# Will this change to a Trainium2 kernel pass its check?

The kernel runs 3 model parts in a row (starcoder3, gmlpb, pe) on the 8 cores of one Trainium2 chip. It is written with Tile and Bass and kept as a source tree under src/, which a build step joins into one file. The check builds it, runs it in the instruction-level simulator with the race detector on, and compares the outputs with a reference. The source before the change passes.

## The change

~~~diff
--- a/src/gmlp/order.py
+++ b/src/gmlp/order.py
@@ -4,10 +4,12 @@
 from src.star.order import fill
 def run(s):
     ring, big = s.banks.ring(1, 2), s.banks.ring(3, 4)
-    x, ready = s.y0[:64, :512], s.m["y0", 0]
+    x, ready = s.y0[:64, :512], list(s.m["y0", 0])
     for b in (0, 1):
         enter.norm_in(s, b, x, ready)
-        fill(s, 2 if b else 5)
+        fill(s, 2)
+        if b == 0:
+            down.own(s, 0, 64, 80, s.down_ring, s.act)
         enter.turn(s, b, ring)
         enter.project(s, b, big)
         if b == 0:
@@ -23,12 +25,10 @@
         if b == 0:
             plan.load_win1(s, (3,), s.m["gate"])
             plan.load_rest1(s)
-            down.pull(s, 0, 4, 1)
         fill(s, 2)
         out = (s.gX, s.y1)[b]
         ready = [gate.leave(s, b, ring, x, out)]
         if b == 0:
-            down.own(s, 0, 4, 1)
             down.send_rows(s, 0)
             s.sp.wait(win0_over, (s.pe, s.pe.n))
             eplan.load(s, ("w_k",), None)
--- a/src/gmlp/pos.py
+++ b/src/gmlp/pos.py
@@ -9,7 +9,7 @@
             last = pe.e.transpose(half(ps)[:, r * 128 : (r + 1) * 128], s.wpos_raw[:, p, r * 128 : (r + 1) * 128], s.c["ident"])
         done = pe.mark(last)
         reads.append(done)
-        clock.wait(done, s.m["residual_sent"], s.m["h_read"])
+        clock.wait(done, s.m["residual_sent"], s.m["h_read"], s.m["folded", 0])
         out, src = s.posT[b][:, :, p * 128 : (p + 1) * 128], half(ps)[:, :512].rearrange("p (r q) -> p r q", r=4)
         mark = clock.mark(clock.e.copy(out, src) if clock is s.act else clock.e.tensor_copy(out, src))
         ring.give(i, mark)
--- a/src/pe/order.py
+++ b/src/pe/order.py
@@ -10,11 +10,12 @@
     enter.own_columns(s, s.pid["pool"])
     plan.store_y1(s)
     enter.normalise(s, [B(i) for i in (1, 2, 3, 4)])
-    down.pull(s, 1, 0, 5)
+    down.pull(s)
     big, small = B(1, 2), B(3, 4)
     for n in ("w_k", "w_q", "w_v"):
         qkv.evacuate(s, n, qkv.block(s, n, big), big, small)
     qkv.turn_v(s, small)
+    down.send(s, 3)
     sr, tr, mr = B(1, 2), B(3, 4), B(5)
     for u in range(9):
         if u < 6:
@@ -29,20 +30,21 @@
     attend.send(s)
     fill(s, 99)
     s.m["down_over"] = [(s.pe, s.pe.n)]
-    down.own(s, 1, 0, 5)
+    down.own_pulled(s)
     down.send_rows(s, 1)
-    for j in (3, 4, 5):
-        down.send_group2(s, j, s.m["emixall"])
     for t in range(3):
         out.tile(s, t, B(1, 2))
     out.send_stats(s)
-    down.own_block(s, 3, B(0), s.act)
-    down.own_block(s, 4, B(5), s.act)
+    down.send(s, 4)
+    down.own(s, 3, 0, 80, B(0), s.act)
     out.normalise(s, B(3))
-    down.own_block(s, 5, B(0), s.act)
+    down.send(s, 5, after=s.m["eh2"])
+    down.own(s, 4, 0, 80, B(0), s.act)
     down.send_rows(s, 2)
     mlp.up(s, B(1, 2, 3))
     out.send_residual(s)
     mlp.down(s, B(4, 5, 6, 7))
+    down.own(s, 5, 0, 80, B(0), s.act)
+    down.send_rows(s, 3)
     mlp.own(s, B(1, 2))
 
--- a/src/schedule.py
+++ b/src/schedule.py
@@ -50,7 +50,7 @@
 def finish(s, done):
     s.pool.wait(*s.exchange.last, *s.exchange.reads)
     s.pool.mark(s.pool.e.nop())
-    shown = {"all2": s.all2, "out1": s.out1, **{("all0", g): t for g, t in enumerate(s.all0)}}
+    shown = {"all2": s.all2, "out1": s.out1, **{("all0", r): t for r, t in enumerate(s.all0)}}
     for key, t in shown.items():
         count, n = s.m[key]
         done[count.sem, n] = [t[:, :]]
@@ -59,9 +59,9 @@
         done[e.sem, e.n] = []
     done[s.act.sem, s.act.n] = rest + [b[:] for b in s.arena.banks]
 def store(nc, s, outs):
-    for g, (f, n) in enumerate(down.GROUPS):
-        nc.sync.dma_start(out=outs[0][:, f * 512 : (f + n) * 512], in_=s.all0[g][:, :])
-        if g == 0:
+    for r, (f, n) in enumerate(down.ROWS):
+        nc.sync.dma_start(out=outs[0][:, f * 512 : (f + n) * 512], in_=s.all0[r][:, :])
+        if r == 0:
             nc.sync.dma_start(out=outs[1], in_=s.out1[:, :])
     nc.sync.dma_start(out=outs[2], in_=s.all2[:, :])
 
--- a/src/star/down.py
+++ b/src/star/down.py
@@ -3,17 +3,18 @@
 from src.common.plan import region
 from src.star.config import N, CHUNKS, TILES, D
 GROUPS = ((0, 1), (1, 2), (3, 3))
+ROWS = ((0, 1), (1, 2), (3, 2), (5, 1))
 def place(s):
     s.wd = region(s, "B").take("wd", [128, 6, D])
     e = region(s, "E")
     one = e.take("part1", [128, TILES, 1024])
     s.bd80 = region(s, "E").take("bd80", [80, D])
     s.part = [region(s, "E", 10240).take("part0", [128, TILES, 512]), one, e.take("part2", [128, TILES, 1536])]
-    at = 25600
-    s.red = [region(s, "E", at).take("red0", [80, 512]), region(s, "E", at + 1024).take("red1", [80, 1024])]
+    s.red = region(s, "E", 25600).take("red", [80, 1024])
+    s.got0 = region(s, "G", s.xown_byte).take("got0", [80, 8, 512])
+    s.got = region(s, "D").take("got", [80, 8, 1536])
     s.y0 = region(s, "C").take("y0", [80, D])
-    s.got = region(s, "D").take("got", [80, 8, 1536])
-    s.all0 = [s.nc.dram_tensor(f"all0_{g}", [640, 512 * n], s.y0.dtype) for g, (_, n) in enumerate(GROUPS)]
+    s.all0 = [s.nc.dram_tensor(f"all0_{r}", [640, 512 * n], s.y0.dtype) for r, (_, n) in enumerate(ROWS)]
 def load(s, after):
     s.m["bd80"] = s.stream.load(s.bd80, s.ins[N + "b_down"].partition_broadcast(80), after)
     s.m["wd"] = s.stream.slices(s.wd, rows(s.ins[N + "w_down"]), 1)
@@ -35,41 +36,45 @@
         pe.wait(s.m["wd"][k])
         last = pe.e.matmul(ps, lhsT=s.hid[:, k, t * 128 : (t + 1) * 128], rhs=s.wd[:, k, j * 512 : (j + 1) * 512], start=k == 0, stop=k == 5)
     done = pe.mark(last)
-    over = (s.m["mixall_read"], s.m.get("x2b"), s.m.get(("part_read", 0)) if g == 2 else None)
+    over = (s.m["mixall_read"], s.m.get("x2b"), s.m["part_sent", 0] if g == 2 else None)
     clock.wait(done, *over)
     out = s.part[g][:, t, at : at + 512]
     mark = clock.mark(clock.e.copy(out, ps) if clock is s.act else clock.e.tensor_copy(out, ps))
     ring.give(b, mark)
     s.m.setdefault(("partial", g), {})[j, t] = mark
-def signal(s, g, t0, n):
-    s.m["ready", g, t0] = s.exchange.signal(f"rdy{g}_{t0}", [m for (_, t), m in s.m["partial", g].items() if t0 <= t < t0 + n])
-def pull(s, g, t0, n):
-    s.pool.wait(*s.m["mixall_read"], *s.m.get("red_free", []))
-    done, read = s.exchange.pull(f"dn{g}_{t0}", s.red[g][16 * t0 : 16 * (t0 + n)], s.part[g][:, t0 : t0 + n], "R (S p) i f -> S (i p) f", s.m["ready", g, t0])
-    s.m.setdefault(("sum", g), []).append(done)
-    s.m.setdefault(("part_read", g), []).append(read)
-def own(s, g, t0, n):
-    f, w = GROUPS[g]
-    p, js = slice(16 * t0, 16 * (t0 + n)), slice(f * 512, (f + w) * 512)
-    s.dve.wait(s.m["sum", g], s.m["x2b"])
+def signal(s):
+    s.m["ready"] = s.exchange.signal("rdy", list(s.m["partial", 1].values()))
+def pull(s):
+    s.m["sum"], s.m["part_read"] = s.exchange.pull("dn1", s.red, s.part[1], "R (S p) i f -> S (i p) f", s.m["ready"])
+def own_pulled(s):
+    s.dve.wait(s.m["sum"], s.m["x2b"])
     x = s.x2s.rearrange("p R f -> p (R f)")
-    mark = s.dve.mark(s.dve.e.tensor_tensor(s.y0[p, js], s.red[g][p], x[p, js], ALU.add))
-    s.m.setdefault(("y0", g), []).append(mark)
-    s.m.setdefault("red_free", []).append(mark)
-def send_group2(s, j, after):
-    at = slice(512 * (j - 3), 512 * (j - 2))
-    marks = [m for (jj, _), m in s.m["partial", 2].items() if jj == j]
-    s.m["got", j] = s.exchange.scatter(f"dn{j}", s.got[:, :, at], s.part[2][:, :, at], "R (S p) i f -> S (i p) R f", [*marks, after])
-def own_block(s, j, ring, clock):
+    mark = s.dve.mark(s.dve.e.tensor_tensor(s.y0[:, 512:1536], s.red, x[:, 512:1536], ALU.add))
+    s.m["y0", 1] = s.m["y0", 2] = mark
+def send(s, j, t0=0, n=TILES, after=None):
+    g = 2 if j else 0
+    at = slice(512 * (j - 3), 512 * (j - 2)) if j else slice(0, 512)
+    got = s.got if j else s.got0
+    marks = [m for (jj, t), m in s.m["partial", g].items() if jj == j and t0 <= t < t0 + n]
+    if (j, t0) == (0, 0):
+        marks.append(s.exchange.signal("free", [s.m["residual_sent"], *s.m["h_read"]]))
+    mark = s.exchange.scatter(f"dn{j}_{t0}", got[16 * t0 : 16 * (t0 + n), :, at], s.part[g][:, t0 : t0 + n, at], "R (S p) i f -> S (i p) R f", [*marks, after])
+    s.m.setdefault(("got", j), []).append(mark)
+    s.m.setdefault(("part_sent", g), []).append(s.exchange.read)
+def own(s, j, first, last, ring, clock):
     js = slice(j * 512, (j + 1) * 512)
-    res = (s.c["ident"][:80, :80], s.x2s.rearrange("p R f -> p (R f)")[:, js], s.m["x2b"])
-    b, ps, mark = fold(s, s.got[:, :, 512 * (j - 3) : 512 * (j - 2)], 80, s.m["got", j], ring, [res])
+    got = s.got[:, :, 512 * (j - 3) : 512 * (j - 2)] if j else s.got0
+    res = (s.c["ident"][:last, :last], s.x2s.rearrange("p R f -> p (R f)")[:last, js], s.m["x2b"])
+    b, ps, mark = fold(s, got, last, s.m["got", j], ring, [res])
     clock.wait(mark)
-    done = clock.mark(clock.e.copy(s.y0[:, js], ps) if clock is s.act else clock.e.tensor_copy(s.y0[:, js], ps))
+    out, src = s.y0[first:last, js], ps[first:last]
+    done = clock.mark(clock.e.copy(out, src) if clock is s.act else clock.e.tensor_copy(out, src))
     ring.give(b, done)
-    s.m.setdefault(("y0", 2), []).append(done)
-def send_rows(s, g):
-    f, w = GROUPS[g]
-    out = s.all0[g][:, :].rearrange("(i s p) f -> s i p f", s=8, p=16)
-    s.m["all0", g] = s.exchange.to_root(f"y0_{g}", lambda rank: out[rank], s.y0[:, f * 512 : (f + w) * 512], s.m["y0", g])
+    s.m["folded", j] = mark
+    s.m["y0", j] = [*s.m.get(("y0", j), []), done]
+def send_rows(s, r):
+    f, w = ROWS[r]
+    out = s.all0[r][:, :].rearrange("(i s p) f -> s i p f", s=8, p=16)
+    ready = [s.m["y0", j] for j in range(f, f + w)]
+    s.m["all0", r] = s.exchange.to_root(f"y0_{r}", lambda rank: out[rank], s.y0[:, f * 512 : (f + w) * 512], ready)
 
--- a/src/star/order.py
+++ b/src/star/order.py
@@ -91,7 +91,7 @@
     for t in range(5):
         for third, _ in enumerate(out.tile(s, t, wo)):
             next(s.attention, None)
-            if t >= 2 and third == 1:
+            if t in (2, 3) and third == 1:
                 norm2.turn(s, t - 2, s.flip_ring)
         norm2.send_stats(s, t)
         if t:
@@ -100,12 +100,14 @@
     attention_over = [(s.pe, s.pe.n), (s.dve, s.dve.n), (s.act, s.act.n), (s.pool, s.pool.n), *s.m["mix_read"]]
     ring = B(2, 3, 4)
     up.block(s, 0, 0, ring)
-    norm2.turn(s, 3, s.flip_ring)
+    norm2.turn(s, 2, s.flip_ring)
     norm2.normalise(s, 4)
     up.block(s, 0, 1, ring)
+    norm2.turn(s, 3, s.flip_ring)
+    up.block(s, 0, 2, ring)
     norm2.turn(s, 4, s.flip_ring)
     down.send_residual(s)
-    for m in range(2, 6):
+    for m in range(3, 6):
         up.block(s, 0, m, ring)
     down.load(s, [s.m["h2", 4], *s.m["mixall_read"], *(s.m["acc", 1, j] for j in range(3)), s.m["vT", 1], s.m["kv_read", 1]])
     gplan.load_first(s, attention_over)
@@ -116,24 +118,23 @@
         if m == 2:
             for t in range(2):
                 down.partial(s, 0, t, s.down_ring, (s.dve, s.act)[t % 2])
-            down.signal(s, 0, 0, 2)
-        if m == 3:
-            down.pull(s, 0, 0, 2)
+            down.send(s, 0, 0, 2)
     up_over = [(s.pe, s.pe.n), (s.act, s.act.n)]
     for t in (2, 3):
         down.partial(s, 0, t, s.down_ring, (s.dve, s.act)[t % 2])
-    down.signal(s, 0, 2, 2)
-    down.pull(s, 0, 2, 2)
-    gplan.load_second(s, up_over, s.m["sum", 0])
+    down.send(s, 0, 2, 2)
+    gplan.load_second(s, up_over, s.m["got", 0])
     eplan.load_early(s, up_over)
-    down.own(s, 0, 0, 4)
     s.bulk = iter([(0, 4)] + [(j, t) for j in range(1, 6) for t in range(5)])
+    fill(s, 1)
+    down.send(s, 0, 4, 1)
+    down.own(s, 0, 0, 64, s.down_ring, s.act)
 def fill(s, n):
     for _ in range(n):
         j, t = next(s.bulk, (None, None))
         if j is None:
             return
         down.partial(s, j, t, s.down_ring, s.act)
-        if (j, t) in ((0, 4), (2, 4)):
-            down.signal(s, *((0, 4, 1) if j == 0 else (1, 0, 5)))
+        if (j, t) == (2, 4):
+            down.signal(s)
 
~~~

## Review

The diff rewrites transfers in src/star/down.py, makes red one tile and adds got0 in region G at s.xown_byte; part0 in region E and got in region D keep their places. Which lines of src/star/down.py place these tiles, and which waits do partial, pull, own and send_residual carry before the change?

~~~text
$ cat -n src/star/down.py | sed -n '1,80p'
1	from src.common.fold import fold
2	from src.common.kit import ALU, rows
3	from src.common.plan import region
4	from src.star.config import N, CHUNKS, TILES, D
5	GROUPS = ((0, 1), (1, 2), (3, 3))
6	def place(s):
7	    s.wd = region(s, "B").take("wd", [128, 6, D])
8	    e = region(s, "E")
9	    one = e.take("part1", [128, TILES, 1024])
10	    s.bd80 = region(s, "E").take("bd80", [80, D])
11	    s.part = [region(s, "E", 10240).take("part0", [128, TILES, 512]), one, e.take("part2", [128, TILES, 1536])]
12	    at = 25600
13	    s.red = [region(s, "E", at).take("red0", [80, 512]), region(s, "E", at + 1024).take("red1", [80, 1024])]
14	    s.y0 = region(s, "C").take("y0", [80, D])
15	    s.got = region(s, "D").take("got", [80, 8, 1536])
16	    s.all0 = [s.nc.dram_tensor(f"all0_{g}", [640, 512 * n], s.y0.dtype) for g, (_, n) in enumerate(GROUPS)]
17	def load(s, after):
18	    s.m["bd80"] = s.stream.load(s.bd80, s.ins[N + "b_down"].partition_broadcast(80), after)
19	    s.m["wd"] = s.stream.slices(s.wd, rows(s.ins[N + "w_down"]), 1)
20	def send_residual(s):
21	    s.m["x2s"] = s.exchange.scatter("x2", s.x2s, s.x2, "R (S p) i f -> S (i p) R f", [s.m["x2", t] for t in range(TILES)])
22	    s.m["residual_sent"] = s.exchange.read
23	def add_bias(s):
24	    x = s.x2s.rearrange("p R f -> p (R f)")
25	    s.dve.wait(s.m["x2s"], s.m["bd80"])
26	    s.m["x2b"] = s.dve.mark(s.dve.e.tensor_tensor(x, x, s.bd80, ALU.add))
27	def partial(s, j, t, ring, clock):
28	    pe = s.pe
29	    g = next(i for i, (f, n) in enumerate(GROUPS) if f <= j < f + n)
30	    at = 512 * (j - GROUPS[g][0])
31	    c = next(i for i, (f, n) in enumerate(CHUNKS) if f <= t < f + n)
32	    b, ps = ring.take(pe)
33	    pe.wait(s.m["hid", c])
34	    for k in range(6):
35	        pe.wait(s.m["wd"][k])
36	        last = pe.e.matmul(ps, lhsT=s.hid[:, k, t * 128 : (t + 1) * 128], rhs=s.wd[:, k, j * 512 : (j + 1) * 512], start=k == 0, stop=k == 5)
37	    done = pe.mark(last)
38	    over = (s.m["mixall_read"], s.m.get("x2b"), s.m.get(("part_read", 0)) if g == 2 else None)
39	    clock.wait(done, *over)
40	    out = s.part[g][:, t, at : at + 512]
41	    mark = clock.mark(clock.e.copy(out, ps) if clock is s.act else clock.e.tensor_copy(out, ps))
42	    ring.give(b, mark)
43	    s.m.setdefault(("partial", g), {})[j, t] = mark
44	def signal(s, g, t0, n):
45	    s.m["ready", g, t0] = s.exchange.signal(f"rdy{g}_{t0}", [m for (_, t), m in s.m["partial", g].items() if t0 <= t < t0 + n])
46	def pull(s, g, t0, n):
47	    s.pool.wait(*s.m["mixall_read"], *s.m.get("red_free", []))
48	    done, read = s.exchange.pull(f"dn{g}_{t0}", s.red[g][16 * t0 : 16 * (t0 + n)], s.part[g][:, t0 : t0 + n], "R (S p) i f -> S (i p) f", s.m["ready", g, t0])
49	    s.m.setdefault(("sum", g), []).append(done)
50	    s.m.setdefault(("part_read", g), []).append(read)
51	def own(s, g, t0, n):
52	    f, w = GROUPS[g]
53	    p, js = slice(16 * t0, 16 * (t0 + n)), slice(f * 512, (f + w) * 512)
54	    s.dve.wait(s.m["sum", g], s.m["x2b"])
55	    x = s.x2s.rearrange("p R f -> p (R f)")
56	    mark = s.dve.mark(s.dve.e.tensor_tensor(s.y0[p, js], s.red[g][p], x[p, js], ALU.add))
57	    s.m.setdefault(("y0", g), []).append(mark)
58	    s.m.setdefault("red_free", []).append(mark)
59	def send_group2(s, j, after):
60	    at = slice(512 * (j - 3), 512 * (j - 2))
61	    marks = [m for (jj, _), m in s.m["partial", 2].items() if jj == j]
62	    s.m["got", j] = s.exchange.scatter(f"dn{j}", s.got[:, :, at], s.part[2][:, :, at], "R (S p) i f -> S (i p) R f", [*marks, after])
63	def own_block(s, j, ring, clock):
64	    js = slice(j * 512, (j + 1) * 512)
65	    res = (s.c["ident"][:80, :80], s.x2s.rearrange("p R f -> p (R f)")[:, js], s.m["x2b"])
66	    b, ps, mark = fold(s, s.got[:, :, 512 * (j - 3) : 512 * (j - 2)], 80, s.m["got", j], ring, [res])
67	    clock.wait(mark)
68	    done = clock.mark(clock.e.copy(s.y0[:, js], ps) if clock is s.act else clock.e.tensor_copy(s.y0[:, js], ps))
69	    ring.give(b, done)
70	    s.m.setdefault(("y0", 2), []).append(done)
71	def send_rows(s, g):
72	    f, w = GROUPS[g]
73	    out = s.all0[g][:, :].rearrange("(i s p) f -> s i p f", s=8, p=16)
74	    s.m["all0", g] = s.exchange.to_root(f"y0_{g}", lambda rank: out[rank], s.y0[:, f * 512 : (f + w) * 512], s.m["y0", g])
~~~

The lines place part0 and red at fixed offsets in region E and got in D; partial waits for mixall_read and x2b, and send_residual stores residual_sent. The order hunk moves norm2.turn and replaces pull by scatter. In which order does src/star/order.py issue turns, send_residual, add_bias and the partials, and on which rings?

~~~text
$ cat -n src/star/order.py | sed -n '60,139p'
60	    for j in (1, 2):
61	        for part in qkv.block(s, 1, j, accs):
62	            next(units)
63	        qkv.evacuate(s, 1, j, *part, accs)
64	        qkv.rotate(s, 1, j, s.flip_ring)
65	    qkv.receive_kv(s, 1)
66	    qkv.rotate(s, 1, None, s.flip_ring)
67	    qkv.turn_v(s, (3, 4), s.flip_ring)
68	    s.attention = units
69	def _small_loads(s):
70	    raw = Count(s.tc, "tables_raw")
71	    for t, n in ((s.ga, "g_a"), (s.ba, "b_a")):
72	        raw.add(s.act.e.dma_start(out=t, in_=s.ins[N + n].rearrange("(p k) -> p k", p=128)), 16)
73	    for t, n in zip(s.raw_tables, ("cos", "sin")):
74	        s.m["tables_raw"] = raw.add(s.act.e.dma_start(out=t, in_=s.ins[N + n].rearrange("(p t) w -> p t w", p=128)), 16)
75	def _units(s):
76	    for u in range(18):
77	        if u < 15:
78	            attend.scores(s, u, s.score_ring)
79	            attend.soften(s, u, s.score_ring)
80	        if u >= 3 and u % 3 == 2:
81	            attend.product(s, (u - 5) // 3 + 0, s.mix_ring)
82	            attend.send(s, (u - 5) // 3)
83	        if 2 <= u < 17:
84	            attend.turn(s, u - 2, s.flip_ring)
85	        yield
86	def back(s):
87	    B = s.banks.ring
88	    wo = B(0, 1)
89	    for _ in range(5):
90	        next(s.attention)
91	    for t in range(5):
92	        for third, _ in enumerate(out.tile(s, t, wo)):
93	            next(s.attention, None)
94	            if t >= 2 and third == 1:
95	                norm2.turn(s, t - 2, s.flip_ring)
96	        norm2.send_stats(s, t)
97	        if t:
98	            norm2.normalise(s, t - 1)
99	    s.m["mixall_read"] = [(s.pe, s.pe.n)]
100	    attention_over = [(s.pe, s.pe.n), (s.dve, s.dve.n), (s.act, s.act.n), (s.pool, s.pool.n), *s.m["mix_read"]]
101	    ring = B(2, 3, 4)
102	    up.block(s, 0, 0, ring)
103	    norm2.turn(s, 3, s.flip_ring)
104	    norm2.normalise(s, 4)
105	    up.block(s, 0, 1, ring)
106	    norm2.turn(s, 4, s.flip_ring)
107	    down.send_residual(s)
108	    for m in range(2, 6):
109	        up.block(s, 0, m, ring)
110	    down.load(s, [s.m["h2", 4], *s.m["mixall_read"], *(s.m["acc", 1, j] for j in range(3)), s.m["vT", 1], s.m["kv_read", 1]])
111	    gplan.load_first(s, attention_over)
112	    down.add_bias(s)
113	    s.down_ring = B(5, 6, 7, 0)
114	    for m in range(6):
115	        up.block(s, 1, m, ring)
116	        if m == 2:
117	            for t in range(2):
118	                down.partial(s, 0, t, s.down_ring, (s.dve, s.act)[t % 2])
119	            down.signal(s, 0, 0, 2)
120	        if m == 3:
121	            down.pull(s, 0, 0, 2)
122	    up_over = [(s.pe, s.pe.n), (s.act, s.act.n)]
123	    for t in (2, 3):
124	        down.partial(s, 0, t, s.down_ring, (s.dve, s.act)[t % 2])
125	    down.signal(s, 0, 2, 2)
126	    down.pull(s, 0, 2, 2)
127	    gplan.load_second(s, up_over, s.m["sum", 0])
128	    eplan.load_early(s, up_over)
129	    down.own(s, 0, 0, 4)
130	    s.bulk = iter([(0, 4)] + [(j, t) for j in range(1, 6) for t in range(5)])
131	def fill(s, n):
132	    for _ in range(n):
133	        j, t = next(s.bulk, (None, None))
134	        if j is None:
135	            return
136	        down.partial(s, j, t, s.down_ring, s.act)
137	        if (j, t) in ((0, 4), (2, 4)):
138	            down.signal(s, *((0, 4, 1) if j == 0 else (1, 0, 5)))
~~~

The printed order calls norm2.turn for tile 2 before up.block(s, 0, 0); the change calls it after. partial waits for hid by CHUNKS, so chunk width decides. Which lines set CHUNKS, xown_byte and h_read, and who uses the D, G and E regions?

~~~text
$ grep -rnE 'CHUNKS =|TILES =|xown_byte|"h_read"|h2T|region\(s, "[DGE]"|regions? =|xown|flip_ring =' src
src/pe/config.py:2:T, D, TILES = 384, 1024, 3
src/pe/plan.py:19:    s.ex2, s.exown = a.take("ex2", [128, TILES, 128]), a.take("exown", [128, TILES, 128])
src/pe/plan.py:24:    s.elm = region(s, "E", 28672).take("elm", [48, D])
src/pe/plan.py:28:    g = region(s, "G", 2304, 4864)
src/pe/plan.py:31:    q = region(s, "G", s.xown_byte, s.xown_byte + 4096)
src/pe/plan.py:32:    r = region(s, "G", s.xown_byte + 8192, s.q_byte)
src/pe/enter.py:9:    s.m["exown"] = s.pool.mark(s.pool.e.tensor_copy(s.exown, from_))
src/pe/out.py:17:    dve.wait(done, s.m["els"], s.m["exown"])
src/pe/out.py:21:    x2 = dve.mark(dve.e.scalar_tensor_tensor(s.ex2[:, t], d, 1.0, s.exown[:, t], ALU.mult, ALU.add, accum_out=s.est[:, t, 0:1]))
src/schedule.py:31:    g = s.g = region(s, "G")
src/gmlp/pos.py:12:        clock.wait(done, s.m["residual_sent"], s.m["h_read"])
src/gmlp/plan.py:8:    d = region(s, "D")
src/gmlp/plan.py:10:    old = region(s, "G", s.xown_byte)
src/gmlp/plan.py:19:    s.rows_a, s.rows_c = d.take("rows_a", [128, 1024]), region(s, "D", 28672).take("rows_c", [128, 1024])
src/gmlp/plan.py:20:    s.y1 = region(s, "D", 27648).take("y1", [64, 512])
src/star/down.py:8:    e = region(s, "E")
src/star/down.py:10:    s.bd80 = region(s, "E").take("bd80", [80, D])
src/star/down.py:11:    s.part = [region(s, "E", 10240).take("part0", [128, TILES, 512]), one, e.take("part2", [128, TILES, 1536])]
src/star/down.py:13:    s.red = [region(s, "E", at).take("red0", [80, 512]), region(s, "E", at + 1024).take("red1", [80, 1024])]
src/star/down.py:15:    s.got = region(s, "D").take("got", [80, 8, 1536])
src/star/first.py:7:    f, b, d = region(s, "F"), region(s, "B"), region(s, "D")
src/star/first.py:12:    s.x80 = region(s, "D", 18432).take("x80", [80, D])
src/star/config.py:3:TILES = 5
src/star/config.py:7:CHUNKS = ((0, 2), (2, 3))
src/star/norm2.py:9:    t = region(s, "G", 2304, 2304 + 2560)
src/star/norm2.py:15:    s.h2 = region(s, "D").take("h2", [128, TILES, 8, 3, 128])
src/star/norm2.py:38:    s.m["h_read"] = [*s.m.get("h_read", []), s.exchange.read]
src/star/up.py:7:    q = region(s, "G", s.q_byte)
src/star/attend.py:11:    e = region(s, "E")
src/star/qkv.py:14:    s.x2s = region(s, "G", at).take("x2s", [80, 8, 384])
src/star/out.py:8:    s.xown_byte = g.at_ - g.first
src/star/out.py:9:    s.xown = g.take("xown", [128, TILES, 384])
src/star/out.py:16:    s.m["xown"] = st.load(s.xown, x[:, :, bass.ds(pid * 384, 384)])
src/star/out.py:32:    dve.wait(done, s.m["xown"])
src/star/out.py:33:    x2 = dve.mark(dve.e.scalar_tensor_tensor(s.x2[:, t], ps[:, :384], 1.0, s.xown[:, t], ALU.mult, ALU.add, accum_out=st[:, 0:1]))
~~~

CHUNKS is ((0, 2), (2, 3)), so up.block of chunk 0 takes tiles 0 and 1, and the later turn of tile 2 precedes chunk 1. got0 starts at xown_byte, set in src/star/out.py:8. Which tiles follow xown there, and who last reads or writes them?

~~~text
$ cat -n src/star/out.py | sed -n '1,42p'
1	from concourse import bass
2	from src.common.kit import ALU, ACT, rows
3	from src.common.plan import region
4	from src.star.config import N, TILES
5	def place(s):
6	    c, g = region(s, "C"), s.g
7	    s.wo = c.take("wo", [128, 24, 384])
8	    s.xown_byte = g.at_ - g.first
9	    s.xown = g.take("xown", [128, TILES, 384])
10	    s.x2 = g.take("x2", [128, TILES, 384])
11	    tail = region(s, "F", 24 * 1024)
12	    s.bo = tail.take("bo", [1, 384])
13	    s.junk = tail.take("junk", [128, 384])
14	def load(s, pid):
15	    st, x = s.stream, s.ins[N + "x"].rearrange("(t p) n -> p t n", p=128)
16	    s.m["xown"] = st.load(s.xown, x[:, :, bass.ds(pid * 384, 384)])
17	    s.m["bo"] = st.load(s.bo, s.ins[N + "b_o"].unsqueeze(0))
18	    s.m["wo"] = st.slices(s.wo, rows(s.ins[N + "w_o"]), 12)
19	def tile(s, t, ring):
20	    pe, dve, act = s.pe, s.dve, s.act
21	    b, ps = ring.take(pe)
22	    pe.wait(s.m["bo"], s.m["ones"])
23	    pe.e.matmul(ps[:, :384], lhsT=s.c["ones"][:1, :], rhs=s.bo, start=True, stop=False)
24	    pe.wait(s.m["mixall", t])
25	    for k in range(24):
26	        pe.wait(s.m["wo"][k])
27	        last = pe.e.matmul(ps[:, :384], lhsT=s.mixall[t][:, k // 3, k % 3], rhs=s.wo[:, k], start=False, stop=k == 23)
28	        if k % 8 == 7 and k < 23:
29	            yield
30	    done = pe.mark(last)
31	    st = s.norm_st[:, t]
32	    dve.wait(done, s.m["xown"])
33	    x2 = dve.mark(dve.e.scalar_tensor_tensor(s.x2[:, t], ps[:, :384], 1.0, s.xown[:, t], ALU.mult, ALU.add, accum_out=st[:, 0:1]))
34	    ring.give(b, x2)
35	    act.wait(x2, s.m.get(("x2", t - 1)))
36	    s.m["x2", t] = act.mark(act.e.activation(s.junk, s.x2[:, t], ACT.Square, accum_out=st[:, 1:2]))
37	    yield
~~~

The grep pointed to src/star/norm2.py lines 9, 15 and 38: stats in G, h2 in D, and h_read collected from exchange reads. Who reads x2 and who writes h2, which ring and slot does turn use, and what does h_read cover?

~~~text
$ cat -n src/star/norm2.py | sed -n '1,70p'
1	from src.common import norm
2	from src.common.banks import half
3	from src.common.clock import Ring
4	from src.common.kit import F32, ALU
5	from src.common.plan import region
6	from src.common.vectors import col
7	from src.star.config import N, TILES, D
8	def place(s):
9	    t = region(s, "G", 2304, 2304 + 2560)
10	    s.norm_st = t.take("norm_st", [128, TILES, 2], F32)
11	    s.norm_got = [t.take(f"norm_got{i}", [128, 8, 2], F32) for i in range(TILES)]
12	    s.norm_c = [t.take(f"norm_c{i}", [128, 7], F32) for i in range(TILES)]
13	    s.hn = Ring([t.take(f"hn{i}", [128, 384]) for i in range(2)])
14	    s.hown = [s.g.take(f"hown{i}", [128, 3, 128]) for i in range(TILES)]
15	    s.h2 = region(s, "D").take("h2", [128, TILES, 8, 3, 128])
16	def send_stats(s, t):
17	    s.m["stats", t] = s.exchange.gather(f"st{t}", s.norm_got[t], s.norm_st[:, t], "R p t -> S p R t", [s.m["x2", t]])
18	def normalise(s, t):
19	    dve, c = s.dve, s.norm_c[t]
20	    norm.finish1(s, s.norm_got[t], c, D, s.m["stats", t])
21	    slot, hn = s.hn.take(dve)
22	    mark = dve.mark(dve.e.tensor_scalar(hn, s.x2[:, t], c[:, 0:1], c[:, 3:4], ALU.subtract, ALU.mult))
23	    s.m["hn", t] = (slot, hn, mark)
24	def turn(s, t, ring):
25	    pe = s.pe
26	    slot, hn, mark = s.m["hn", t]
27	    b, ps = ring.take(pe)
28	    pe.wait(mark)
29	    for m in range(3):
30	        last = pe.e.transpose(half(ps)[:, m * 128 : (m + 1) * 128], hn[:, m * 128 : (m + 1) * 128], s.c["ident"])
31	    done = pe.mark(last)
32	    s.hn.give(slot, done)
33	    s.dve.wait(done)
34	    for m in range(3):
35	        mark = s.dve.mark(s.dve.e.tensor_scalar(s.hown[t][:, m], half(ps)[:, m * 128 : (m + 1) * 128], col(s, N + "g_m", m), col(s, N + "b_m", m), ALU.mult, ALU.add))
36	    ring.give(b, mark)
37	    s.m["h2", t] = s.exchange.gather(f"h{t}", s.h2[:, t], s.hown[t], "R p h t -> S p R h t", [mark])
38	    s.m["h_read"] = [*s.m.get("h_read", []), s.exchange.read]
~~~

hown0 follows xown and x2, so the 8192 bytes of got0 reach into it; the hn ring alternates two slots and the later turn 2 still precedes normalise(s, 4). x2 is read by normalise and send_residual. The grep pointed to src/gmlp/plan.py:8-20 for tiles in D and G: which lie over got0 and got, and what do their loads wait for?

~~~text
$ cat -n src/gmlp/plan.py | sed -n '1,70p'
1	from src.common.kit import BF, F32, rows
2	from src.common.plan import region
3	from src.gmlp.config import N
4	def place(s):
5	    f, c, a = region(s, "F"), region(s, "C", 6144), region(s, "A")
6	    s.win = [f.take("win0", [128, 4, 3072]), a.take("win1", [128, 4, 3072])]
7	    s.wout = [c.take("wout0", [128, 12, 512]), a.take("wout1", [128, 12, 512])]
8	    d = region(s, "D")
9	    s.wpos_raw = d.take("wpos_raw", [128, 4, 512])
10	    old = region(s, "G", s.xown_byte)
11	    s.posT = [old.take(f"posT{b}", [128, 4, 512]) for b in (0, 1)]
12	    s.gX = d.take("gX", [64, 512], F32)
13	    s.gxn, s.ghT = d.take("gxn", [64, 512]), d.take("ghT", [128, 4, 64])
14	    s.uv = d.take("uv", [128, 1536])
15	    s.sv, s.mixed = d.take("sv", [128, 4, 192]), d.take("mixed", [128, 4, 192])
16	    s.gate, s.gpT = d.take("gate", [64, 8, 192]), d.take("gpT", [128, 12, 64])
17	    s.gs = [d.take(f"gs{b}", [128, 192]) for b in (0, 1)]
18	    s.bs = [d.take(f"bs{b}", [128, 192]) for b in (0, 1)]
19	    s.rows_a, s.rows_c = d.take("rows_a", [128, 1024]), region(s, "D", 28672).take("rows_c", [128, 1024])
20	    s.y1 = region(s, "D", 27648).take("y1", [64, 512])
21	    s.gsm, s.gtmp = d.take("gsm", [128, 48], F32), d.take("gtmp", [64, 512], F32)
22	    s.bin_rows, s.bout_rows = [s.rows_a, s.rows_c], [s.rows_a[96:97, :512], s.rows_a[96:97, 512:]]
23	def load_first(s, after):
24	    st, ins = s.stream, s.ins
25	    s.m["win", 0] = st.slices(s.win[0], rows(ins[N + "w_in0"]), 1, after)
26	    s.m["wout", 0] = st.slices(s.wout[0], rows(ins[N + "w_out0"]), 6)
27	def _rows(s, out, b):
28	    return [s.stream.load(out[32 * i : 32 * i + 1, :], b[i * 1024 : (i + 1) * 1024].unsqueeze(0)) for i in range(3)]
29	def load_second(s, up_over, quiet):
30	    st, ins = s.stream, s.ins
31	    s.sp.wait(*up_over)
32	    s.m["bin", 0] = _rows(s, s.rows_a, ins[N + "b_in0"])
33	    s.sp.wait(*quiet)
34	    s.m["wpos", 0] = st.load(s.wpos_raw, rows(ins[N + "w_pos0"]))
35	    s.m["bout"] = [st.load(s.bout_rows[b], ins[N + f"b_out{b}"].unsqueeze(0)) for b in (0, 1)]
36	    s.m["gsbs"] = []
37	    for b in (0, 1):
38	        s.m["gsbs"] += [st.load(s.gs[b], ins[N + f"g_s{b}"].partition_broadcast(128)), st.load(s.bs[b], ins[N + f"b_s{b}"].partition_broadcast(128))]
39	    load_win1(s, (0, 1), None)
40	def load_win1(s, ks, after):
41	    s.sp.wait(after)
42	    w = rows(s.ins[N + "w_in1"])
43	    for k in ks:
44	        s.m.setdefault(("win", 1), []).append(s.stream.load(s.win[1][:, k : k + 1], w[:, k : k + 1]))
45	def load_rest1(s):
46	    s.m["bin", 1] = _rows(s, s.rows_c, s.ins[N + "b_in1"])
47	    s.m["wpos", 1] = s.stream.load(s.wpos_raw, rows(s.ins[N + "w_pos1"]), s.m["pos_turned", 0])
48	    s.m["wout", 1] = s.stream.slices(s.wout[1], rows(s.ins[N + "w_out1"]), 6)
~~~

h_read gathers exchange.read after each of the turns. The change takes the result of exchange.signal as a wait mark and lists exchange.read per scatter. In src/common/exchange.py, which engine and queue carry scatter, gather, pull and signal, and what do the returned marks and exchange.read prove?

~~~text
$ cat -n src/common/exchange.py | sed -n '1,80p'
1	from concourse.replica_groups import CoreAddress, get_dma_mask_from_physical, logical_to_physical_core_id
2	from src.common.clock import Count
3	from src.common.kit import ALU
4	ALL = [list(range(8))]
5	LANES = 6
6	ROOT_TOTAL = 96
7	class Exchange:
8	    def __init__(self, tc, pool):
9	        self.tc, self.pool, self.n = tc, pool, 0
10	        self.lanes = [Count(tc, f"sent{i}") for i in range(LANES)]
11	        self.last, self.reads = [None] * LANES, []
12	    def _lane(self):
13	        i = self.n % LANES
14	        self.n += 1
15	        self.pool.wait(self.last[i])
16	        return i, self.lanes[i]
17	    def _send(self, name, out, in_, after, sizes, **form):
18	        arrived = Count(self.tc, "x_" + name)
19	        barrier = {} if self.n else dict(bir_kernel_barrier=ALL)
20	        i, lane = self._lane()
21	        self.pool.wait(*after)
22	        self.pool.e.remote_dma_broadcast_einops(out, in_, arrived.sem, lane.sem, sizes=sizes or None, **form, **barrier)
23	        self.last[i] = self.read = lane.expect(self.pool.e.remote_dma_broadcast_local_sem_inc)
24	        return arrived.expect(16)
25	    def signal(self, name, after=()):
26	        arrived = Count(self.tc, "x_" + name)
27	        i, lane = self._lane()
28	        self.pool.wait(*after)
29	        ins = self.pool.e.remote_sem_update_broadcast(arrived.sem, lane.sem).ins
30	        self.last[i] = lane.expect(ins.local_sem_inc())
31	        return arrived.expect(ins.remote_sem_inc())
32	    def pull(self, name, out, in_, pattern, ready, **sizes):
33	        read = Count(self.tc, "x_" + name)
34	        i, lane = self._lane()
35	        self.pool.wait(ready)
36	        ins = self.pool.e.remote_dma_broadcast_einops(out, in_, read.sem, lane.sem, reduce=pattern, op=ALU.add, sizes=sizes or None).ins
37	        self.last[i] = lane.expect(self.pool.e.remote_dma_broadcast_local_sem_inc)
38	        self.reads.append(read.expect(ins.remote_sem_inc()))
39	        return self.last[i], self.reads[-1]
40	    def gather(self, name, out, in_, pattern, after=(), **sizes):
41	        return self._send(name, out, in_, after, sizes, repeat=pattern)
42	    def scatter(self, name, out, in_, pattern, after=(), **sizes):
43	        return self._send(name, out, in_, after, sizes, rearrange=pattern)
44	    def to_root(self, name, out_of, in_, after=()):
45	        return self._direct(name, lambda rank: [(0, out_of(rank), in_)], 16, ROOT_TOTAL, after)
46	    def to_group(self, name, parts_of, after=()):
47	        near = lambda rank: [(4 * (rank // 4) + r, out, in_) for out, in_ in parts_of(rank) for r in range(4)]
48	        n = 16 * len(near(0))
49	        return self._direct(name, near, n, n, after)
50	    def _direct(self, name, sends_of, most, total, after):
51	        arrived = Count(self.tc, "x_" + name)
52	        i, lane = self._lane()
53	        self.pool.wait(*after)
54	        local, arrivals = {}, [0] * 8
55	        for arm in self.pool.e.switch_core_id():
56	            rank, base = arm.logical % 8, arm.logical - arm.logical % 8
57	            engines = 0
58	            for to, out, in_ in sends_of(rank):
59	                phys = logical_to_physical_core_id(base + to, arm.node_id_4)
60	                peer, mask = CoreAddress.from_physical(phys), get_dma_mask_from_physical(arm.pa.phys, phys)
61	                self.pool.e.remote_dma(out, in_, arrived.sem, lane.sem, peer.pnc, peer.rid, mask)
62	                engines += mask.bit_count()
63	                if rank not in local:
64	                    arrivals[to] += mask.bit_count()
65	            local[rank] = engines
66	            if engines < most:
67	                self.pool.e.nop().then_inc(lane.sem, most - engines)
68	            if total == ROOT_TOTAL and rank:
69	                self.pool.e.nop().then_inc(arrived.sem, total)
70	        assert all(a == total or not a for a in arrivals), arrivals
71	        self.last[i] = self.read = lane.expect(most)
72	        return arrived.expect(total)
~~~

src/gmlp/plan.py:11 lays posT over the 8192 bytes of got0 and lines 8-21 put gmlp tiles under got in D. scatter does not wait for the receivers, whereas signal collects all cores. In src/gmlp/order.py, how many fills run, and where do pos, own and the last D readers stand?

~~~text
$ cat -n src/gmlp/order.py | sed -n '1,60p'
1	from src.gmlp import enter, gate, plan, pos
2	from src.pe import plan as eplan
3	from src.star import down
4	from src.star.order import fill
5	def run(s):
6	    ring, big = s.banks.ring(1, 2), s.banks.ring(3, 4)
7	    x, ready = s.y0[:64, :512], s.m["y0", 0]
8	    for b in (0, 1):
9	        enter.norm_in(s, b, x, ready)
10	        fill(s, 2 if b else 5)
11	        enter.turn(s, b, ring)
12	        enter.project(s, b, big)
13	        if b == 0:
14	            win0_over = (s.pe, s.pe.n)
15	        pos.turn(s, b, ring, s.act)
16	        enter.send_side(s, b)
17	        if b == 0:
18	            plan.load_win1(s, (2,), s.m["sv"])
19	        else:
20	            eplan.load(s, ("w_q",), s.m["sv"])
21	        fill(s, 3)
22	        gate.mix(s, b, big)
23	        if b == 0:
24	            plan.load_win1(s, (3,), s.m["gate"])
25	            plan.load_rest1(s)
26	            down.pull(s, 0, 4, 1)
27	        fill(s, 2)
28	        out = (s.gX, s.y1)[b]
29	        ready = [gate.leave(s, b, ring, x, out)]
30	        if b == 0:
31	            down.own(s, 0, 4, 1)
32	            down.send_rows(s, 0)
33	            s.sp.wait(win0_over, (s.pe, s.pe.n))
34	            eplan.load(s, ("w_k",), None)
35	        x = out
36	    eplan.load(s, ("w_v",), s.m["gate"])
37	    gate.send(s, ready[0])
38	    eplan.load(s, ("w_o", "w_up", "w_down"), s.m["all1", 0])
39	    eplan.load_scales(s)
40	    s.m["block1_over"] = [(s.pe, s.pe.n), (s.dve, s.dve.n), (s.act, s.act.n)]
~~~

The diff moves send(s, 3) right after qkv.turn_v with no after mark, where the old group waited for emixall. The bulk list puts (3, 4) at index 15. In src/pe/order.py, how many fills precede that point, and which exchanges has the pool passed by then?

~~~text
$ cat -n src/pe/order.py | sed -n '1,60p'
1	from src.common import consts
2	from src.pe import attend, enter, mlp, out, plan, qkv
3	from src.star import down
4	from src.star.order import fill
5	def run(s):
6	    B = s.banks.ring
7	    consts.build_late(s)
8	    qkv.tables(s, B(1, 2))
9	    fill(s, 4)
10	    enter.own_columns(s, s.pid["pool"])
11	    plan.store_y1(s)
12	    enter.normalise(s, [B(i) for i in (1, 2, 3, 4)])
13	    down.pull(s, 1, 0, 5)
14	    big, small = B(1, 2), B(3, 4)
15	    for n in ("w_k", "w_q", "w_v"):
16	        qkv.evacuate(s, n, qkv.block(s, n, big), big, small)
17	    qkv.turn_v(s, small)
18	    sr, tr, mr = B(1, 2), B(3, 4), B(5)
19	    for u in range(9):
20	        if u < 6:
21	            attend.scores(s, u, sr)
22	            attend.soften(s, u, sr)
23	        if u in (5, 8):
24	            attend.product(s, (u - 5) // 3, mr)
25	        if 2 <= u < 8:
26	            attend.turn(s, u - 2, tr)
27	        if u in (1, 2, 4, 5, 6):
28	            fill(s, 1)
29	    attend.send(s)
30	    fill(s, 99)
31	    s.m["down_over"] = [(s.pe, s.pe.n)]
32	    down.own(s, 1, 0, 5)
33	    down.send_rows(s, 1)
34	    for j in (3, 4, 5):
35	        down.send_group2(s, j, s.m["emixall"])
36	    for t in range(3):
37	        out.tile(s, t, B(1, 2))
38	    out.send_stats(s)
39	    down.own_block(s, 3, B(0), s.act)
40	    down.own_block(s, 4, B(5), s.act)
41	    out.normalise(s, B(3))
42	    down.own_block(s, 5, B(0), s.act)
43	    down.send_rows(s, 2)
44	    mlp.up(s, B(1, 2, 3))
45	    out.send_residual(s)
46	    mlp.down(s, B(4, 5, 6, 7))
47	    mlp.own(s, B(1, 2))
~~~

Fills number 1 + 7 + 7 + 4 = 19 before send(3), so indices 0 to 18 include (3, 4) at 15, and (2, 4) at 10 signals inside block b=1, ahead of gate.leave. posT is written after both folds. Which exchanges between there and send(3) collect all 8 cores, and where is eh2 set?

~~~text
$ grep -rnE 'exchange\.|"eh2"|"all1"|"sum"|red_free|part_read|"block1_over"|"down_over"|fill\(|"emixall"|def (store_y1|own_columns|send|leave|fold)|exchange_' src
src/pe/mlp.py:9:        pe.wait(s.m["e", "w_up"], s.m["eh2"])
src/pe/mlp.py:27:            clock.wait(done, *s.m["down_over"])
src/pe/mlp.py:32:        s.m["egot", j] = s.exchange.scatter(f"edn{j}", s.egot[:48, :, j * 512 : (j + 1) * 512], s.epart[:, :, j * 512 : (j + 1) * 512], "R (S p) i f -> S (i p) R f", marks)
src/pe/mlp.py:37:    dve.wait(mark, s.m["elm"], s.m["ex2s"], *s.m["down_over"])
src/pe/mlp.py:46:    s.m["all2"] = s.exchange.to_root("y2", lambda rank: out[rank], s.y2, marks)
src/pe/order.py:9:    fill(s, 4)
src/pe/order.py:28:            fill(s, 1)
src/pe/order.py:30:    fill(s, 99)
src/pe/order.py:31:    s.m["down_over"] = [(s.pe, s.pe.n)]
src/pe/order.py:35:        down.send_group2(s, j, s.m["emixall"])
src/pe/plan.py:9:    s.all1 = c.take("all1", [128, 4, 512])
src/pe/plan.py:10:    s.emixall = c.take("emixall", [128, 8, T])
src/pe/plan.py:12:    s.ehT, s.eh2, s.ex2s = a.take("ehT", [128, 8, T]), a.take("eh2", [128, 8, T]), a.take("ex2s", [48, 8, 128])
src/pe/plan.py:49:def store_y1(s):
src/pe/plan.py:50:    s.m["out1"] = s.stream.load(s.out1[:, :].rearrange("(i p) f -> p i f", p=128), s.all1, [s.m["all1", 0], s.m["all1", 3]])
src/pe/enter.py:6:def own_columns(s, pid):
src/pe/enter.py:8:    s.pool.wait(s.m["all1", 0], s.m["block1_over"])
src/pe/enter.py:12:    dve.wait(s.m["all1", 0], s.m["block1_over"])
src/pe/enter.py:28:    act.wait(s.m["block1_over"])
src/pe/attend.py:33:def send(s):
src/pe/attend.py:34:    s.m["emixall"] = s.exchange.gather("emix", s.emixall, s.emix, "R p t -> S p R t", [s.m["emix", h] for h in (0, 1)])
src/pe/out.py:12:    pe.wait(s.m["emixall"])
src/pe/out.py:25:def send_stats(s):
src/pe/out.py:26:    s.m["est"] = s.exchange.gather("est", s.egot_st, s.est, "R p i t -> S p R i t", [s.m["ex2", t] for t in range(TILES)])
src/pe/out.py:27:def send_residual(s):
src/pe/out.py:28:    s.m["ex2s"] = s.exchange.scatter("ex2", s.ex2s, s.ex2, "R (S p) i f -> S (i p) R f", [s.m["ex2", t] for t in range(TILES)])
src/pe/out.py:42:    s.m["eh2"] = s.exchange.gather("eh", s.eh2, s.ehown, "R p t -> S p R t", [mark])
src/schedule.py:51:    s.pool.wait(*s.exchange.last, *s.exchange.reads)
src/common/consts.py:2:def fill(s, t, value, *cuts):
src/common/consts.py:14:    s.m["ident"] = fill(s, t["ident"], 0.0, (eq, 1.0, 0, [[-1, 128]], 1))
src/common/consts.py:15:    s.m["ones"] = fill(s, t["ones"], 1.0)
src/common/consts.py:16:    s.m["rot_half"] = fill(s, t["rot_half"], 0.0, (eq, -1.0, -64, [[-1, 128]], 1), (eq, 1.0, 64, [[-1, 128]], 1))
src/common/consts.py:17:    s.m["diag"] = fill(s, t["diag"], 0.0, (ge, -1e30, 0, [[-1, 128]], 1))
src/common/consts.py:18:    s.m["edge"] = fill(s, t["edge"], 0.0, (gt, -1e30, 0, [[1, 128]], -1))
src/common/fold.py:1:def fold(s, got, p, arrived, ring, extra=()):
src/common/fold.py:11:def fold_halves(s, got, p, n, arrived, ring, bias):
src/gmlp/order.py:10:        fill(s, 2 if b else 5)
src/gmlp/order.py:21:        fill(s, 3)
src/gmlp/order.py:27:        fill(s, 2)
src/gmlp/order.py:38:    eplan.load(s, ("w_o", "w_up", "w_down"), s.m["all1", 0])
(78 lines in all)
~~~

The order shows enter.own_columns, plan.store_y1 and enter.normalise ahead of qkv and send(3), all without a visible barrier in those lines. In src/pe/enter.py, what does the normalised input wait for, and does it or the pool prove that all 8 cores have left gate.leave with its tiles in D?

~~~text
$ cat -n src/pe/enter.py | sed -n '1,60p'
1	from src.common import norm
2	from src.common.banks import half
3	from src.common.kit import ALU, ACT
4	from src.common.vectors import col
5	from src.pe.config import N, TILES
6	def own_columns(s, pid):
7	    from_ = s.all1[:, 0:TILES, s.ds((pid % 4) * 128, 128)]
8	    s.pool.wait(s.m["all1", 0], s.m["block1_over"])
9	    s.m["exown"] = s.pool.mark(s.pool.e.tensor_copy(s.exown, from_))
10	def normalise(s, rings):
11	    dve, pe, act = s.dve, s.pe, s.act
12	    dve.wait(s.m["all1", 0], s.m["block1_over"])
13	    for t in range(TILES):
14	        last = dve.e.bn_stats(s.eln[:, t, 0:6], s.all1[:, t])
15	    dve.wait(dve.mark(last))
16	    for t in range(TILES):
17	        last = dve.e.bn_aggr(s.eln[:, t, 6:8], s.eln[:, t, 0:6])
18	    norm.rsqrt(s, s.eln[:, :, 7], s.esmall[:, 0], s.esmall[:, 1], s.esmall[:, 2], [dve.mark(last)])
19	    banks = [r.take(pe) for r in rings]
20	    for t in range(TILES):
21	        slot, xn = s.exn.take(dve)
22	        mark = dve.mark(dve.e.tensor_scalar(xn, s.all1[:, t], s.eln[:, t, 6:7], s.esmall[:, 0, t : t + 1], ALU.subtract, ALU.mult))
23	        pe.wait(mark)
24	        for k in range(4):
25	            last = pe.e.transpose(half(banks[k][1])[:, t * 128 : (t + 1) * 128], xn[:, k * 128 : (k + 1) * 128], s.c["ident"])
26	        done = pe.mark(last)
27	        s.exn.give(slot, done)
28	    act.wait(s.m["block1_over"])
29	    s.m["ehT"] = [None] * 8
30	    for k in range(4):
31	        e = dve if k % 2 else act
32	        e.wait(done)
33	        for kk in (k, k + 4):
34	            out, src, g, b = s.ehT[:, kk], half(banks[k][1])[:, :384], col(s, N + "g_a", kk), col(s, N + "b_a", kk)
35	            ins = act.e.activation(out, src, ACT.Identity, bias=b, scale=g) if e is act else dve.e.tensor_scalar(out, src, g, b, ALU.mult, ALU.add)
36	            s.m["ehT"][kk] = e.mark(ins)
37	        rings[k].give(banks[k][0], s.m["ehT"][k + 4])
~~~

src/pe/enter.py:8 makes the pool wait for all1 key 0, while store_y1 at src/pe/plan.py:50 also waits for key 3; eh2 is set at src/pe/out.py:42. In src/gmlp/gate.py, from which of the 8 cores does each key arrive, and which D tiles does leave read?

~~~text
$ grep -rnE '^' src/gmlp/gate.py
1:from src.common.banks import half
2:from src.common.kit import ALU, ACT
3:from src.common.vectors import col
4:from src.gmlp.config import N, P
5:def mix(s, b, ring):
6:    dve, pe, act = s.dve, s.pe, s.act
7:    full = [128, 4, 192]
8:    dve.wait(s.m["sv"], *s.m["gsbs"])
9:    dve.wait(dve.mark(dve.e.tensor_tensor(s.sv, s.sv, s.gs[b].unsqueeze(1).to_broadcast(full), ALU.mult)))
10:    ready = dve.mark(dve.e.tensor_tensor(s.sv, s.sv, s.bs[b].unsqueeze(1).to_broadcast(full), ALU.add))
11:    pe.wait(ready, *s.m["posT", b])
12:    marks = []
13:    for two in range(2):
14:        i, ps = ring.take(pe)
15:        for p in (2 * two, 2 * two + 1):
16:            o = ps[:, 192 * (p % 2) : 192 * (p % 2) + 192]
17:            for r in range(4):
18:                last = pe.e.matmul(o, lhsT=s.posT[b][:, r, p * 128 : (p + 1) * 128], rhs=s.sv[:, r], start=r == 0, stop=r == 3)
19:        done = pe.mark(last)
20:        clock = dve if two else act
21:        clock.wait(done, *s.m.get("mixed_free", []))
22:        for p in (2 * two, 2 * two + 1):
23:            o, bias = ps[:, 192 * (p % 2) : 192 * (p % 2) + 192], col(s, N + f"b_pos{b}", p)
24:            if clock is act:
25:                mark = act.mark(act.e.activation(s.mixed[:, p], o, ACT.Identity, bias=bias, scale=1.0))
26:            else:
27:                mark = dve.mark(dve.e.tensor_scalar(s.mixed[:, p], o, bias, None, ALU.add))
28:        ring.give(i, mark)
29:        marks.append(mark)
30:    s.m["gate"] = s.exchange.scatter(f"gate{b}", s.gate, s.mixed, "R (S p) i f -> S (i p) R f", marks)
31:    s.m["mixed_free"] = [s.exchange.read]
32:def leave(s, b, ring, x, out):
33:    dve, pe, act = s.dve, s.pe, s.act
34:    u, gate, thirds = s.uv[:P, :], s.gate.rearrange("p R f -> p (R f)"), []
35:    dve.wait(s.m["gate"], s.m["gelu"])
36:    for j in range(3):
37:        c = slice(512 * j, 512 * j + 512)
38:        mark = dve.mark(dve.e.tensor_tensor(u[:, c], u[:, c], gate[:, c], ALU.mult))
39:        i, ps = ring.take(pe)
40:        pe.wait(mark)
(64 lines in all)
~~~

Lines 1 to 40 of src/gmlp/gate.py showed mix and the start of leave, not the senders of all1, so that question stays open. Per-core ownership of 16 rows in every 128-row tile makes arrival from all cores likely. Still unread are fold for 64 rows, the place of x2s, and the tiles of the last MLP. Does the check find a fault in any of them?

## Verdict

1. The change scatters group 0 into got0 in G, folds it on the PE, sends column blocks 3 to 5 at separate points of the order, and delays the turns of tiles 2 to 4.
2. The weightiest memory is got0: it takes 8*512*2 = 8192 bytes at xown_byte, over xown (3840), x2 (3840) and 512 bytes of hown0. src/star/out.py:33 orders xown; residual_sent and h_read cover x2 and hown0. The signal "free" collects both before the first scatter, and exchange.py:25-31 counts its arrivals. Closed.
3. posT reuses those bytes (gmlp/plan.py:11). pos.turn follows both folds and now waits for the PE mark "folded". Closed.
4. Turns: chunk 0 is tiles 0 and 1. Turn 2 still precedes normalise 4 and chunk 1, so two hn slots suffice. Closed.
5. part2 overlaps part0 at E 10240; part_sent replaces part_read. Closed.
6. Fills before send(3): 1+7+7+4 = 19, past index 15 of (3, 4). Closed.
7. send(3) drops emixall and writes D. The pool earlier waits for all1 key 0 (pe/enter.py:8). That arrival likely proves all cores left gate.leave. gate.send was unread: open, weighed as safe.
8. Also open, weighed as safe: fold with 64 rows, x2s placement, and x2s and got living past mlp.down. In the read order no wait cycle appeared.

Forecast: passes.

## The check

~~~text
tile_stack_starcoder3_gmlpb_pe.py: 39 modules, 1659 lines
Relative error of output 0 in the simulator: 5.265e-03
Relative error of output 1 in the simulator: 7.726e-03
Relative error of output 2 in the simulator: 8.421e-03
1 passed
~~~

## What the pass rests on

The verdict is confirmed: the check printed 1 passed, which shows that the open points of fold, x2s and gate.send caused no failure. The new scatter writes other cores' got0 over xown, x2 and hown0. Does the safety of those writes rest on the signal named free, or do the arrivals of x2s and h2 already order them?

The signal free in down.send makes each core wait until all 8 cores have finished the transfers that read x2 (residual_sent) and hown (h_read). got0 covers x2 and part of hown0. Without it, the partial marks still wait for x2b and so for the arrival of x2s, but an arrival on one core does not show that the sender finished its reads for other receivers. The first scatter can then overwrite x2 on another core, which should appear as a RaceCondition.

~~~diff
--- a/src/star/down.py
+++ b/src/star/down.py
@@ -56,8 +56,6 @@
     at = slice(512 * (j - 3), 512 * (j - 2)) if j else slice(0, 512)
     got = s.got if j else s.got0
     marks = [m for (jj, t), m in s.m["partial", g].items() if jj == j and t0 <= t < t0 + n]
-    if (j, t0) == (0, 0):
-        marks.append(s.exchange.signal("free", [s.m["residual_sent"], *s.m["h_read"]]))
     mark = s.exchange.scatter(f"dn{j}_{t0}", got[16 * t0 : 16 * (t0 + n), :, at], s.part[g][:, t0 : t0 + n, at], "R (S p) i f -> S (i p) R f", [*marks, after])
     s.m.setdefault(("got", j), []).append(mark)
     s.m.setdefault(("part_sent", g), []).append(s.exchange.read)
~~~

Data race: the race detector likely reports a RaceCondition between the remote scatter dn0_0 into got0 and an earlier access to x2; the build likely passes.

~~~text
tile_stack_starcoder3_gmlpb_pe.py: 39 modules, 1657 lines
E   concourse.bass_interp.WorkerRaceCondition: Worker process crashed during simulation: 1 (exit code 1), 2 (exit code 1), 3 (exit code 1), 4 (exit code 1), 5 (exit code 1), 6 (exit code 1), 7 (exit code 1)
E   Worker 1 raised bass_rust.RaceCondition: Multi-core race on timed_kernel/got0_204: prior op issued by core 0, current op issued by core 4 (detected on core 0)
E   WRITE(timed_kernel/got0_204) without proper synchronization with prior op READ(timed_kernel/x2_134) that updates sent0 to 64, but this WRITE only waited on sent0 >= 48. The prior op reads the source of core 0's remote-DMA group 48: 8 of 8 directions arrived; core 0 semaphore 143: arrival value 6, this WRITE is ordered after 0; core 5 semaphore 143: arrival value 10, this WRITE is ordered after 0; core 1 semaphore 143: arrival value 10, this WRITE is ordered after 0; core 3 semaphore 143: arrival value 10, this WRITE is ordered after 0; core 7 semaphore 143: arrival value 10, this WRITE is ordered after 0; core 2 semaphore 143: arrival value 12, this WRITE is ordered after 0; core 4 semaphore 143: arrival value 10, this WRITE is ordered after 16; core 6 semaphore 143: arrival value 12, this WRITE is ordered after 0 (semaphore values counted in increments since the start of the program).
E   Prior Instruction I-19233 :  PL RemoteDMABroadcastHostgenTriggerAnt wait:S[sent0]>=48 out=[dt.bfloat16@timed_kernel/x2s_168_set:[[3072, 80], [1, 3072]]] in=[dt.bfloat16@timed_kernel/x2_134_set:[[1920, 128], [1, 1920]]] contiguous_bytes=768 remote_sem=143 remote_sem_name=x_x2 local_sem_update=SyncUpdate(sync_type='semaphore', id=116, ant_name='sent0', update_mode='sem-add-imm', update_value=16, update_reg=None) src_stride_d=4194304 src_stride_i=262144 src_stride_j=768 dst_stride_s=768 dst_stride_i=262144 dst_stride_j=4194304 dim_i=16 dim_j=5 dst_shared=False cce=0 cce_dtype=0 replica_group_size=8 port_peer_only=False  layer=timed_kernel
E   Current Instruction I-19468 :  PL RemoteDMABroadcastHostgenTriggerAnt wait:S[act]>=64 out=[dt.bfloat16@timed_kernel/got0_204_set:[[4096, 32], [1, 4096]]] in=[dt.bfloat16@timed_kernel/part0_201_set:[[2560, 128], [1, 1024]]] contiguous_bytes=1024 remote_sem=144 remote_sem_name=x_dn0_0 local_sem_update=SyncUpdate(sync_type='semaphore', id=117, ant_name='sent1', update_mode='sem-add-imm', update_value=16, update_reg=None) src_stride_d=4194304 src_stride_i=262144 src_stride_j=1024 dst_stride_s=1024 dst_stride_i=262144 dst_stride_j=4194304 dim_i=16 dim_j=2 dst_shared=False cce=0 cce_dtype=0 replica_group_size=8 port_peer_only=False  layer=timed_kernel
E   Prior READ AP: PhysicalAccessPattern(ap=[[1920, 1], [384, 5], [1920, 16], [1, 384]], offset=0, dtype=dt.bfloat16, dynamic_ap_info=None, memref='timed_kernel/x2_134', memsetref='timed_kernel/x2_134_set', shape_register=None, bass_ap=None)
E   Current WRITE AP: PhysicalAccessPattern(ap=[[65536, 2], [4096, 16], [1, 512]], offset=2048, dtype=dt.bfloat16, dynamic_ap_info=None, memref='timed_kernel/got0_204', memsetref='timed_kernel/got0_204_set', shape_register=None, bass_ap=None)
E   Shadow view of prior READ:1227
E   Shadow view of current WRITE:1409
E   Prior Instruction Traceback:
E     File "test_sim_stack_starcoder3_gmlpb_pe.py", line 1161, in test_tile_stack_starcoder3_gmlpb_pe
E       _rtest()
E     File "test_sim_stack_starcoder3_gmlpb_pe.py", line 867, in test_tile_stack_starcoder3_gmlpb_pe
E       _ret = tile_stack_starcoder3_gmlpb_pe_kernel(tc, ins, outs)
E     File "src/main.py:17, in tile_stack_starcoder3_gmlpb_pe_kernel
E       schedule__run(tc, {k: whole(v) for k, v in ins.items()}, [whole(o) for o in outs])
E     File "src/schedule.py:24, in schedule__run
E       star_order__back(s)
E     File "src/star/order.py:109, in star_order__back
E       star_down__send_residual(s)
E     File "src/star/down.py:22, in star_down__send_residual
E       s.m["x2s"] = s.exchange.scatter("x2", s.x2s, s.x2, "R (S p) i f -> S (i p) R f", [s.m["x2", t] for t in range(star_config__TILES)])
E     File "src/common/exchange.py:43, in scatter
E       return self._send(name, out, in_, after, sizes, rearrange=pattern)
E     File "src/common/exchange.py:22, in _send
E       self.pool.e.remote_dma_broadcast_einops(out, in_, arrived.sem, lane.sem, sizes=sizes or None, **form, **barrier)
E     File "concourse/bass.py", line 830, in remote_dma_broadcast_einops
E   Current Instruction Traceback:
E     File "test_sim_stack_starcoder3_gmlpb_pe.py", line 1161, in test_tile_stack_starcoder3_gmlpb_pe
E       _rtest()
E     File "test_sim_stack_starcoder3_gmlpb_pe.py", line 867, in test_tile_stack_starcoder3_gmlpb_pe
E       _ret = tile_stack_starcoder3_gmlpb_pe_kernel(tc, ins, outs)
E     File "src/main.py:17, in tile_stack_starcoder3_gmlpb_pe_kernel
E       schedule__run(tc, {k: whole(v) for k, v in ins.items()}, [whole(o) for o in outs])
E     File "src/schedule.py:24, in schedule__run
E       star_order__back(s)
E     File "src/star/order.py:121, in star_order__back
E       star_down__send(s, 0, 0, 2)
E     File "src/star/down.py:59, in star_down__send
...
E       self.pool.e.remote_dma_broadcast_einops(out, in_, arrived.sem, lane.sem, sizes=sizes or None, **form, **barrier)
E     File "concourse/bass.py", line 830, in remote_dma_broadcast_einops
E   (The other workers' errors are in this exception's `raised`, and on stderr.)
1 failed
~~~

## Why

In src/star/down.py the scatter dn0_0 writes got0 on the other cores, over bytes of x2 in region G. The signal free, sent after residual_sent and the h_read marks, holds that scatter back until its arrivals are in. The changed kernel passed; with only the signal removed, the race detector reported a RaceCondition: core 4's write of got0 against core 0's read of x2 by the transfer x2. That write was ordered after the arrivals of x_x2 on core 4, but after none on the other seven cores. The printed report names x2 alone, so the runs do not isolate the part of h_read, which covers hown0.

In these two runs, the scatter over bytes that another core's transfer reads held when it waited for a signal sent after that transfer's completion, and raced without it.

Read before the verdict: src/star/down.py:1-80, src/star/order.py:60-139, src/star/out.py:1-42, src/star/norm2.py:1-70, src/gmlp/plan.py:1-70, src/common/exchange.py:1-80, src/gmlp/order.py:1-60, src/pe/order.py:1-60, src/pe/enter.py:1-60.
